# Will this change to a Trainium2 kernel pass its check?

The kernel runs 3 model parts in a row (internlm, longf, tinymoe) on the 8 cores of one Trainium2 chip. It is written with Tile and Bass and kept as a source tree under src/, which a build step joins into one file. The check builds it, runs it in the instruction-level simulator with the race detector on, and compares the outputs with a reference. The source before the change passes.

## The change

~~~diff
--- a/src/longf/handover.py
+++ b/src/longf/handover.py
@@ -1,6 +1,6 @@
 from src.common.exchange import send_all
 from src.common.routes import order, rank
-from src.internlm.config import tile_of
+from src.internlm.config import UNITS, tile_of
 from src.longf.config import HALO, LOCAL_TILE, LOCAL_TOKEN, MATES, X_IN, X_OUT
 def tile(k, arm, j):
     g, t, s, me = k.nc.gpsimd, k.t, k.s, rank(arm)
@@ -20,6 +20,8 @@
         g.wait_ge(getattr(s, f"x2r{l}"), X_IN)
     l, lo = divmod(LOCAL_TOKEN[me], 128)
     g.tensor_copy(t.lown, t.lx[:, l, :, lo : lo + 64]).then_inc(s.xl, 1)
+def mix_out_sp(k, _):
+    k.nc.sync.wait_ge(k.s.me, UNITS)
 def part_out_sp(k, _):
     k.nc.sync.wait_ge(k.s.pc, 2)
 def halo_out_sp(k, _):
--- a/src/order/attention.py
+++ b/src/order/attention.py
@@ -85,17 +85,16 @@
     heads.pe(k, 4)
     attend.mix_pe(k, 6)
     attend.mix_pe(k, 7)
-    output.next_pe(k, 2, 3, [(s.ve, 4), (s.rp, 4)])
     attend.scores_pe(k, 8)
-    attend.scores_pe(k, 9, [(s.pc, 1)])
-    k.nc.tensor.wait_ge(s.ex, 9)
-    warm.pe(k, 2, 0)
+    attend.scores_pe(k, 9)
+    output.next_pe(k, 2, 0, [(s.ex, 9)])
     attend.turn_pe(k, 8)
     attend.turn_pe(k, 9)
     output.add_pe(k, 0, 5)
     output.add_pe(k, 1, 6)
     attend.mix_pe(k, 8)
     attend.mix_pe(k, 9)
+    k.nc.tensor.wait_ge(s.pc, 1)
     warm.pe(k, 4, 0)
     lproject.pe(k, 0, 0, (s.yb0, 2))
     lproject.pe(k, 1, 1, (s.ex, 10))
@@ -112,9 +111,9 @@
     heads.pe(k, 4)
     attend.mix_pe(k, 6)
     attend.mix_pe(k, 7)
-    output.next_pe(k, 0, 5, [(s.pc, 1)])
     attend.scores_pe(k, 8)
     attend.scores_pe(k, 9)
+    output.next_pe(k, 0, 5, [(s.pc, 1)])
     k.nc.tensor.wait_ge(s.ex, 9)
     warm.pe(k, 2, 0)
     attend.turn_pe(k, 8)
@@ -219,10 +218,10 @@
 def first_dve(k):
     attend.mixed_dve(k, 6)
     attend.mixed_dve(k, 7)
-    output.part_dve(k, 0, 3)
     attend.max_dve(k, 8)
     attend.max_dve(k, 9)
     attend.weigh(k, 8)
+    output.part_dve(k, 0, 0)
     attend.weigh(k, 9)
     output.next_dve(k, 0, 5)
     output.next_dve(k, 1, 6)
--- a/src/order/experts.py
+++ b/src/order/experts.py
@@ -3,7 +3,7 @@
 from src.longf import finish
 from src.tinymoe import down, enter, experts, plan, reduce
 def sp(k):
-    k.stream.window = 4
+    k.stream.window = plan.LONG
     plan.load_pieces(k, 9, 15)
 def pe(k):
     enter.spread_pe(k)
--- a/src/order/longf.py
+++ b/src/order/longf.py
@@ -5,15 +5,15 @@
 from src.tinymoe import gates
 from src.tinymoe import plan as mplan
 def sp(k):
-    k.stream.window = 2
     small = plan.small(k) + mplan.small(k)
     for c in range(12):
         plan.load_rows(k, *(("wo2", c, c + 1) if c < 6 else ("wu", c - 6, c - 5)))
         for part in small[c : c + 1] if c < 11 else small[c:]:
             k.stream.start(*part)
+    mix, part, halo, x = handover.mix_out_sp, handover.part_out_sp, handover.halo_out_sp, handover.out_sp
     mplan.run(k, *(
-        [(1, 0, 2), handover.part_out_sp, "full", (1, 2, 6), ("wd", 0, 6)],
-        [(1, 0, 1), handover.halo_out_sp, "full", (1, 1, 5), handover.out_sp, (1, 5, 6), ("wd", 0, 6), (2, 0, 2)],
+        [(1, 0, 4), mix, (1, 4, 6), ("wd", 0, 2), part, ("wd", 2, 6), (2, 0, 4)],
+        [(1, 0, 4), halo, (1, 4, 6), ("wd", 0, 2), x, ("wd", 2, 6), (2, 0, 5)],
     ))
 def pe(k):
     fill = [(b, lo, lo + 4) for b in range(4) for lo in (0, 4)]
--- a/src/order/mlp.py
+++ b/src/order/mlp.py
@@ -10,8 +10,8 @@
 def sp(k):
     mix, rows, part = scatter.out_sp, mlp.out_sp, parts.out_sp
     mplan.run(k, *(
-        [mix, "full", (2, 0, 6), rows, (3, 0, 6), (4, 0, 6), part, (5, 0, 5), enter.sent_sp, (5, 5, 6), (6, 0, 6), (7, 0, 6), (8, 0, 6)],
-        [mix, "full", (2, 2, 6), (3, 0, 2), rows, (3, 2, 6), (4, 0, 6), (5, 0, 3), part, (5, 3, 6), (6, 0, 6), (7, 0, 6), (8, 0, 6)],
+        [mix, (2, 4, 6), (3, 0, 5), rows, (3, 5, 6), (4, 0, 6), (5, 0, 6), part, "long", (6, 0, 3), (7, 0, 1), enter.sent_sp, (7, 1, 4), (8, 0, 3)],
+        [mix, (2, 5, 6), (3, 0, 6), rows, (4, 0, 6), (5, 0, 6), "long", (6, 0, 1), part, (6, 1, 3), (7, 0, 4), (8, 0, 3)],
     ))
 def pe(k):
     output.begin_pe(k)
--- a/src/tinymoe/plan.py
+++ b/src/tinymoe/plan.py
@@ -1,6 +1,6 @@
 from src.common.arena import LAST, R1, R2, R4, SLOTS
 from src.common.routes import IDS, rank
-from src.common.stream import RING, SHORT
+from src.common.stream import SHORT
 from src.common.types import BF, F32
 from src.internlm.config import MATES, MIX_OUT, PART_OUT, TILES, UNITS
 from src.internlm.norm import there
@@ -18,7 +18,7 @@
 LOCAL = "gp gq rq xs hp hw hr hs mg mu sl sb hd dw yy pd pa sm su".split()
 REMOTE = [*(f"x5r{r}" for r in range(3)), "x6r0", "x6r1", "x7r"]
 SENT = ["x5s", "x6s", "x7s"]
-EARLY = 9
+EARLY, LONG = 6, 4
 def room(k, j):
     s = k.s
     if j >= len(SLOTS):
@@ -60,10 +60,8 @@
     for arm in k.nc.sync.switch_core_id(n=IDS):
         k.stream.window = window
         for step in halves[rank(arm) // MATES]:
-            if step == "full":
-                k.stream.window = RING
-            elif step == "slow":
-                k.stream.window = 2
+            if step == "long":
+                k.stream.window = LONG
             elif isinstance(step, tuple):
                 (load_parts if isinstance(step[0], int) else load_rows)(k, *step)
             else:
~~~

## Review

The diff sets EARLY to 6 and LONG to 4 in src/tinymoe/plan.py and drops the "full" and "slow" steps. The question is which waits room and load_parts place before each weight load, and what EARLY and window decide there.

~~~text
$ cat -n src/tinymoe/plan.py | sed -n '1,80p'
1	from src.common.arena import LAST, R1, R2, R4, SLOTS
2	from src.common.routes import IDS, rank
3	from src.common.stream import RING, SHORT
4	from src.common.types import BF, F32
5	from src.internlm.config import MATES, MIX_OUT, PART_OUT, TILES, UNITS
6	from src.internlm.norm import there
7	from src.longf.config import X_OUT
8	from src.longf.plan import load_rows
9	from src.tinymoe.config import CHUNKS, PIECES
10	PLACES = {
11	    "h": (R1 + 41600, (128, 3, 12, 32), BF), "y2": (R2 + 28288, (96, 1536), BF), "part": (R2 + 3712, (128, 12, 96), BF),
12	    "sg": (R2 + 19072, (128, 2, 4, 96), F32), "hid3": (R2 + 12928, (128, 2, 4, 96), BF),
13	    "got": (R4, (128, 8, 96), BF), "goth": (R4 + 1536, (64, 8, 96), BF), "gm": (R4 + 6400, (128, 12), BF), "gt": (R4 + 6432, (96, 5), BF),
14	    "gtf": (R4 + 6464, (96, 5), F32), "gb": (R4 + 6496, (128, 5, 96), F32), "xn": (R4 + 8416, (128, 384), BF), "hown": (R4 + 9184, (64, 12, 32), BF), "hx": (R2 + 32128, (64, 3, 12, 32), BF),
15	    "tb": (R4 + 9952, (96, 192), BF), "onesf": (LAST, (64, 64), F32), "pickr": (LAST + 256, (64, 32), F32), "picked": (LAST + 384, (64, 12, 32), BF), "diag": (R2 + 19072, (96, 5, 96), BF),
16	    **{f"piece{j}": (SLOTS[j % len(SLOTS)], (128, 4, 1536) if kind == "down" else (128, 12, 512), BF) for j, (kind, _) in enumerate(PIECES)},
17	}
18	LOCAL = "gp gq rq xs hp hw hr hs mg mu sl sb hd dw yy pd pa sm su".split()
19	REMOTE = [*(f"x5r{r}" for r in range(3)), "x6r0", "x6r1", "x7r"]
20	SENT = ["x5s", "x6s", "x7s"]
21	EARLY = 9
22	def room(k, j):
23	    s = k.s
24	    if j >= len(SLOTS):
25	        return [(s.mg, 1), (s.mu, 1), (s.mg, 2)][j - len(SLOTS) : j - len(SLOTS) + 1]
26	    zone_a = [(s.tx, 2 * TILES), (s.sq, there(TILES - 1)), (s.acc, TILES)]
27	    units = [(s.pv, UNITS)]
28	    sends = [(s.nt, 2), (s.x1s, MIX_OUT), (s.x1ps, PART_OUT), (s.x2s, X_OUT)]
29	    return [[(s.tx, 6), (s.sq, 9)], [], zone_a, zone_a, units, units, [(s.lo, 1)], [(s.oo, 3)], [(s.oo, 3)], [(s.up, 3)], [(s.dn, 2), (s.yp, 2)], sends][j]
30	def small(k):
31	    parts = [(k.t.gt, k.ins["tinymoe_gates"][:]), (k.t.gm, k.ins["tinymoe_g_m"].rearrange("(p c) -> p c", c=CHUNKS))]
32	    return [(*k.stream.book(name, 1), *part) for name, part in zip(("gates", "gm"), parts)]
33	def parts_of(k, j):
34	    kind, e = PIECES[j]
35	    dst, src = getattr(k.t, f"piece{j}"), k.ins["tinymoe_w_" + kind][e]
36	    if kind == "down":
37	        src, step = src.rearrange("(f p) n -> p f n", p=128), 1
38	    else:
39	        src, step = src.rearrange("(p c) n -> p c n", c=CHUNKS), 2 if j < EARLY else 4
40	    return [(dst[:, c : c + step], src[:, c : c + step]) for c in range(0, dst.shape[1], step)]
41	def load_parts(k, j, lo, hi):
42	    name, parts = f"piece{j}", parts_of(k, j)
43	    if lo == 0:
44	        for sem, value in room(k, j):
45	            k.nc.sync.wait_ge(sem, value)
46	        if name not in k.stream.numbers:
47	            k.stream.book(name, len(parts))
48	    for n, part in list(zip(k.stream.numbers[name], parts))[lo:hi]:
49	        k.stream.start(n, *part, SHORT if j < EARLY else None)
50	def load_pieces(k, lo, hi):
51	    for j in range(lo, hi):
52	        load_parts(k, j, 0, CHUNKS)
53	def run(k, *halves):
54	    for j in dict.fromkeys(j for half in halves for j, *_ in (step for step in half if isinstance(step, tuple))):
55	        if isinstance(j, int) and f"piece{j}" not in k.stream.numbers:
56	            k.stream.book(f"piece{j}", len(parts_of(k, j)))
57	        elif not isinstance(j, int) and j not in k.stream.numbers:
58	            k.stream.book(j, 6)
59	    window = k.stream.window
60	    for arm in k.nc.sync.switch_core_id(n=IDS):
61	        k.stream.window = window
62	        for step in halves[rank(arm) // MATES]:
63	            if step == "full":
64	                k.stream.window = RING
65	            elif step == "slow":
66	                k.stream.window = 2
67	            elif isinstance(step, tuple):
68	                (load_parts if isinstance(step[0], int) else load_rows)(k, *step)
69	            else:
70	                step(k, rank(arm))
~~~

plan.py shows gate and up pieces from EARLY on split into steps of 4, so fewer parts, room waits only when lo is 0, and window and SHORT going to k.stream. From its import at line 3, the question is how src/common/stream.py uses numbers, window, SHORT and RING, and how readers wait.

~~~text
$ cat -n src/common/stream.py | sed -n '1,80p'
1	from math import prod
2	RING, SHORT, BIG = 16, 1024, 2**15
3	class Stream:
4	    def __init__(self, nc, tc):
5	        self.nc, self.ring = nc, [tc.alloc_semaphore(f"ring{n}") for n in range(RING)]
6	        self.numbers, self.next, self.window, self.big = {}, 0, RING, set()
7	    def book(self, name, count):
8	        assert name not in self.numbers, name
9	        self.numbers[name] = range(self.next, self.next + count)
10	        self.next += count
11	        return self.numbers[name]
12	    def start(self, n, dst, src, cut=None):
13	        if n >= RING:
14	            self.there(self.nc.sync, n - RING)
15	        if prod(dst.shape) >= BIG:
16	            earlier = sorted(m for m in self.big if m < n)
17	            if self.window < RING and len(earlier) >= self.window:
18	                self.there(self.nc.sync, earlier[-self.window])
19	            self.big.add(n)
20	        self.nc.sync.dma_start(dst, src, max_dma_last_dim=cut).then_inc(self.ring[n % RING], 16)
21	    def load(self, name, *parts, cut=None):
22	        for n, (dst, src) in zip(self.book(name, len(parts)), parts):
23	            self.start(n, dst, src, cut)
24	    def wait(self, engine, *names):
25	        for name in names:
26	            for part in range(len(self.numbers[name])):
27	                self.wait_part(engine, name, part)
28	    def wait_part(self, engine, name, part):
29	        self.there(engine, self.numbers[name][part])
30	    def there(self, engine, n):
31	        engine.wait_ge(self.ring[n % RING], 16 * (n // RING + 1))
~~~

The diff edits src/longf/handover.py. The question is what the new mix_out_sp and the older part_out_sp, halo_out_sp and out_sp do on sync.

~~~text
$ cat -n src/longf/handover.py | sed -n '1,60p'
1	from src.common.exchange import send_all
2	from src.common.routes import order, rank
3	from src.internlm.config import tile_of
4	from src.longf.config import HALO, LOCAL_TILE, LOCAL_TOKEN, MATES, X_IN, X_OUT
5	def tile(k, arm, j):
6	    g, t, s, me = k.nc.gpsimd, k.t, k.s, rank(arm)
7	    g.wait_ge(s.yb0, j + 1)
8	    l, m, lo = LOCAL_TILE[me // MATES][tile_of(me // MATES, j)], me % MATES, 64 * (me % 2)
9	    parts = [(t.lx[:, l, m], t.yT[:, j, 0], 0), (t.lx[lo : lo + 64, l, 4 + m // 2], t.yT[0:64, j, 1], lo)]
10	    send_all(g, arm, {peer: parts for peer in order(me)[::2]}, getattr(s, f"x2r{l}"), s.x2s)
11	def halo(k, arm, n):
12	    g, t, s, me = k.nc.gpsimd, k.t, k.s, rank(arm)
13	    g.wait_ge(s.ld, n)
14	    g.wait_ge(s.la, n)
15	    inner = [(t.kk[:, 0, 256:384], t.kk[:, 0, 128:256], 0), (t.kk[0:64, 1, 256:384], t.kk[0:64, 1, 128:256], 0), (t.vv[:, 2], t.vv[:, 1], 0)]
16	    send_all(g, arm, {me ^ 4: inner}, s.x2h, s.x2hs)
17	def own(k, arm):
18	    g, t, s, me = k.nc.gpsimd, k.t, k.s, rank(arm)
19	    for l in range(2):
20	        g.wait_ge(getattr(s, f"x2r{l}"), X_IN)
21	    l, lo = divmod(LOCAL_TOKEN[me], 128)
22	    g.tensor_copy(t.lown, t.lx[:, l, :, lo : lo + 64]).then_inc(s.xl, 1)
23	def part_out_sp(k, _):
24	    k.nc.sync.wait_ge(k.s.pc, 2)
25	def halo_out_sp(k, _):
26	    k.nc.sync.wait_ge(k.s.ld, 1)
27	    k.nc.sync.wait_ge(k.s.la, 1)
28	def out_sp(k, _):
29	    k.nc.sync.wait_ge(k.s.yb0, 2)
30	def sent_sp(k):
31	    k.nc.sync.wait_ge(k.s.x2s, X_OUT)
32	    k.nc.sync.wait_ge(k.s.x2hs, HALO)
~~~

Lines 26 to 29 of stream.py show readers waiting by name and part, and with EARLY at 6 the step in plan.py line 39 cuts the gate and up pieces among 6 to 8 differently. The question is which lines over src/ take PIECES, EARLY, piece names, wait_part or parts_of and so depend on the part count.

~~~text
$ grep -rnE 'PIECES|EARLY|piece|wait_part|parts_of|\bpc\b|\bs\.me\b|handover\.(mix|part)|wait_pieces' src
src/tinymoe/gates.py:16:    pe.wait_ge(s.me, FIRST_UNIT + UNITS)
src/tinymoe/down.py:1:from src.tinymoe.config import BLOCKS, EXPERTS, GROUPS, PIECES, TOKENS
src/tinymoe/down.py:8:    pe, t, s, j = k.nc.tensor, k.t, k.s, PIECES.index(("down", e))
src/tinymoe/down.py:21:            k.stream.wait_part(pe, f"piece{j}", f)
src/tinymoe/down.py:24:                w = getattr(t, f"piece{j}")[:, f, 128 * b : 128 * b + 128]
src/tinymoe/experts.py:2:from src.tinymoe.config import BLOCKS, CHUNKS, PIECES, SOURCES, TOKENS
src/tinymoe/experts.py:7:    pe, t, s, j = k.nc.tensor, k.t, k.s, PIECES.index((kind, e))
src/tinymoe/experts.py:13:    w, acc = getattr(t, f"piece{j}"), rows(k, kind, e)
src/tinymoe/experts.py:14:    parts = len(k.stream.numbers[f"piece{j}"])
src/tinymoe/experts.py:16:        k.stream.wait_part(pe, f"piece{j}", n)
src/tinymoe/config.py:11:PIECES = [("gate", 0), ("up", 0), ("gate", 1), ("up", 1), ("down", 0), ("gate", 2), ("up", 2), ("down", 1),
src/tinymoe/plan.py:9:from src.tinymoe.config import CHUNKS, PIECES
src/tinymoe/plan.py:16:    **{f"piece{j}": (SLOTS[j % len(SLOTS)], (128, 4, 1536) if kind == "down" else (128, 12, 512), BF) for j, (kind, _) in enumerate(PIECES)},
src/tinymoe/plan.py:21:EARLY = 9
src/tinymoe/plan.py:33:def parts_of(k, j):
src/tinymoe/plan.py:34:    kind, e = PIECES[j]
src/tinymoe/plan.py:35:    dst, src = getattr(k.t, f"piece{j}"), k.ins["tinymoe_w_" + kind][e]
src/tinymoe/plan.py:39:        src, step = src.rearrange("(p c) n -> p c n", c=CHUNKS), 2 if j < EARLY else 4
src/tinymoe/plan.py:42:    name, parts = f"piece{j}", parts_of(k, j)
src/tinymoe/plan.py:49:        k.stream.start(n, *part, SHORT if j < EARLY else None)
src/tinymoe/plan.py:50:def load_pieces(k, lo, hi):
src/tinymoe/plan.py:55:        if isinstance(j, int) and f"piece{j}" not in k.stream.numbers:
src/tinymoe/plan.py:56:            k.stream.book(f"piece{j}", len(parts_of(k, j)))
src/internlm/output.py:25:    k.nc.vector.tensor_copy(k.t.pf[:, j, 0:2].rearrange("p b t -> p (b t)"), k.bank[bank][:, 0:256]).then_inc(k.s.pc, 1)
src/internlm/output.py:33:        for sem, value in ((s.te, UNITS), (s.pc, 2), (s.yb0, 2)):
src/internlm/project.py:15:                k.stream.wait_part(pe, w, c // 8)
src/internlm/plan.py:19:LOCAL = "idl con sq tx xe acc rp ra ve kt ke sc mx ex rc nm nw pt te pv me pp pc ob yb0 oo ys yp nt nv".split()
src/internlm/attend.py:40:    free = [(k.s.ve, i + 1), *([(k.s.me, u)] if u else [])]
src/internlm/deliver.py:10:    pe.wait_ge(s.me, FIRST_UNIT + UNITS)
src/internlm/gather.py:6:    g.wait_ge(s.me, GROUP * (ORDER.index(i) + 1))
src/internlm/gather.py:17:    k.nc.gpsimd.wait_ge(k.s.pc, j + 1)
src/common/stream.py:27:                self.wait_part(engine, name, part)
src/common/stream.py:28:    def wait_part(self, engine, name, part):
src/common/exchange.py:13:    pieces = [(p, visits[p][n]) for n in range(max(map(len, visits.values()))) for p in sorted(visits) if n < len(visits[p])]
src/common/exchange.py:15:        mine = pieces[e::engines]
src/common/exchange.py:17:        yield [piece for _, piece in mine[first:] + mine[:first]]
src/common/exchange.py:24:            for engine, pieces in zip(engines, dealt(moves[peer], len(engines), rank(arm), rows)):
src/common/exchange.py:25:                pieces = [([in_], [Dst(out, rid=rid, pnc=pid, write_sem=recv)]) for out, in_ in pieces]
src/common/exchange.py:26:                transfers.append(RemoteDMATransfer(dma_engine_mask=1 << engine, pieces=pieces))
src/common/softmax.py:63:    copy(dst, mix).then_inc(k.s.me, 1)
(50 lines in all)
~~~

The diff shows the new sync step as a wait on me of UNITS, with no transfer; the grep shows down.py and experts.py as the piece readers. The attention.py hunk moves next_pe and part_dve from bank 3 to bank 0. The question is what the two PE orders hold around it.

~~~text
$ cat -n src/order/attention.py | sed -n '44,122p'
44	    attend.scores_pe(k, 0)
45	    attend.scores_pe(k, 1)
46	    project.pe(k, 2, 12, 16)
47	    project.pe(k, 3, 0, 4)
48	    attend.turn_pe(k, 0)
49	    project.pe(k, 3, 4, 6)
50	    attend.turn_pe(k, 1)
51	    attend.mix_pe(k, 0)
52	    project.pe(k, 3, 6, 9)
53	    heads.pe(k, 2)
54	    attend.mix_pe(k, 1)
55	    project.pe(k, 3, 9, 12)
56	    attend.scores_pe(k, 2)
57	    attend.scores_pe(k, 3)
58	    project.pe(k, 3, 12, 16)
59	    attend.turn_pe(k, 2)
60	    turn.pe(k, 4)
61	    attend.turn_pe(k, 3)
62	    attend.mix_pe(k, 2)
63	    heads.pe(k, 3)
64	    attend.mix_pe(k, 3)
65	    attend.scores_pe(k, 4)
66	    attend.scores_pe(k, 5)
67	    project.pe(k, 4, 0, 5)
68	    attend.turn_pe(k, 4)
69	    project.pe(k, 4, 5, 7)
70	    attend.turn_pe(k, 5)
71	    attend.mix_pe(k, 4)
72	    project.pe(k, 4, 7, 8)
73	    attend.mix_pe(k, 5)
74	    attend.scores_pe(k, 6)
75	    attend.scores_pe(k, 7)
76	    project.pe(k, 4, 8, 16)
77	    by_half(k, k.nc.tensor, first_pe, second_pe)
78	def first_pe(k):
79	    s = k.s
80	    k.stream.wait(k.nc.tensor, "xo", "wo")
81	    output.next_pe(k, 0, 5, [(s.ex, 5)])
82	    attend.turn_pe(k, 6)
83	    output.next_pe(k, 1, 6, [(s.ex, 6)])
84	    attend.turn_pe(k, 7)
85	    heads.pe(k, 4)
86	    attend.mix_pe(k, 6)
87	    attend.mix_pe(k, 7)
88	    output.next_pe(k, 2, 3, [(s.ve, 4), (s.rp, 4)])
89	    attend.scores_pe(k, 8)
90	    attend.scores_pe(k, 9, [(s.pc, 1)])
91	    k.nc.tensor.wait_ge(s.ex, 9)
92	    warm.pe(k, 2, 0)
93	    attend.turn_pe(k, 8)
94	    attend.turn_pe(k, 9)
95	    output.add_pe(k, 0, 5)
96	    output.add_pe(k, 1, 6)
97	    attend.mix_pe(k, 8)
98	    attend.mix_pe(k, 9)
99	    warm.pe(k, 4, 0)
100	    lproject.pe(k, 0, 0, (s.yb0, 2))
101	    lproject.pe(k, 1, 1, (s.ex, 10))
102	    output.next_pe(k, 3, 1, [(s.te, 10)])
103	    for u in (10, 11, 12):
104	        lattend.scores_pe(k, u)
105	def second_pe(k):
106	    s = k.s
107	    k.stream.wait(k.nc.tensor, "xo", "wo")
108	    output.next_pe(k, 2, 5, [(s.ex, 5)])
109	    attend.turn_pe(k, 6)
110	    output.next_pe(k, 3, 6, [(s.ex, 6)])
111	    attend.turn_pe(k, 7)
112	    heads.pe(k, 4)
113	    attend.mix_pe(k, 6)
114	    attend.mix_pe(k, 7)
115	    output.next_pe(k, 0, 5, [(s.pc, 1)])
116	    attend.scores_pe(k, 8)
117	    attend.scores_pe(k, 9)
118	    k.nc.tensor.wait_ge(s.ex, 9)
119	    warm.pe(k, 2, 0)
120	    attend.turn_pe(k, 8)
121	    attend.turn_pe(k, 9)
122	    attend.mix_pe(k, 8)
~~~

attention.py shows that next_pe used bank 3 with scores_pe 9 guarded by pc of 1, and that warm.pe and lproject.pe follow. The grep shows free waits at src/internlm/attend.py line 40. The question is which banks scores_pe, turn_pe and mix_pe take for units 8 and 9, with which waits.

~~~text
$ cat -n src/internlm/attend.py | sed -n '1,75p'
1	from src.common import softmax
2	from src.internlm.config import GROUP, ORDER, TILES
3	def where(k, u):
4	    i, g = ORDER[u // GROUP], u % GROUP
5	    if i == 0:
6	        return i, g, 128, k.bank[0][:, 128 * g : 128 * g + 128], k.bank16[4]
7	    if i < TILES - 1:
8	        return i, g, 128 * (i + 1), k.bank[5 + g], k.bank16[4]
9	    two = k.every[:, 0:2] if g == 0 else k.every[:, 2:4]
10	    return i, g, 640, two.rearrange("p b n -> p (b n)"), k.bank16[1 if g else 4]
11	def both(engine, u, sem):
12	    if ORDER[u // GROUP] == 0:
13	        engine.wait_ge(sem, (u | 1) + 1)
14	def scores_pe(k, u, more=()):
15	    i, g, n, s, _ = where(k, u)
16	    free = [*more] if g else [(k.s.ke, i + 1)]
17	    if i == 0:
18	        free += [(k.s.xe, 2 * TILES)]
19	    elif i < TILES - 1:
20	        free += [(k.s.ex, u - 1)] if u >= GROUP else []
21	    else:
22	        free += [(k.s.ve, TILES)] if g else [(k.s.ex, u)]
23	    q, keys = k.t.qkT[:, g, 128 * i : 128 * i + 128], k.t.qkT[:, 2]
24	    softmax.scores_pe(k, u, s, [(q, keys[:, lo : min(lo + 512, n)], lo) for lo in range(0, n, 512)], [(k.t.causal, n - 128)], free)
25	def max_dve(k, u):
26	    both(k.nc.vector, u, k.s.sc)
27	    softmax.max_dve(k, u, where(k, u)[3], where(k, u)[2])
28	def exp_act(k, u):
29	    both(k.nc.scalar, u, k.s.mx)
30	    softmax.exp_act(k, u, where(k, u)[3], where(k, u)[2])
31	def weigh(k, u):
32	    softmax.weigh(k, u, where(k, u)[2])
33	def turn_pe(k, u):
34	    free = [(k.s.ex, 9)] if u == 9 else [(k.s.te, u), (k.s.ke, min(u // GROUP + 2, 4))]
35	    softmax.turn_pe(k, u, where(k, u)[2], where(k, u)[4], free)
36	def turned_act(k, u):
37	    softmax.turned(k, u, where(k, u)[2], where(k, u)[4], k.nc.scalar)
38	def mix_pe(k, u):
39	    i = ORDER[u // GROUP]
40	    free = [(k.s.ve, i + 1), *([(k.s.me, u)] if u else [])]
41	    softmax.mix_pe(k, u, k.bank[7][:, 0:128], [k.t.v[:, j] for j in range(i + 1)], free)
42	def mixed_dve(k, u):
43	    i, g = ORDER[u // GROUP], u % GROUP
44	    softmax.mixed(k, u, k.bank[7][:, 0:128], k.t.mine[:, i, 128 * g : 128 * g + 128], k.nc.vector)
~~~

attend.py shows unit 8 in every[:, 0:2] and unit 9 in every[:, 2:4] of width 640, with turns on bank 4 and bank 1, so next_pe on bank 0 waits for ex of 9. The question is where part_dve, max_dve, weigh and next_dve stand in both halves against the PE order.

~~~text
$ cat -n src/order/attention.py | sed -n '206,262p'
206	    attend.max_dve(k, 5)
207	    attend.weigh(k, 4)
208	    attend.weigh(k, 5)
209	    turn.dve(k, 4, 1)
210	    attend.mixed_dve(k, 4)
211	    attend.mixed_dve(k, 5)
212	    attend.max_dve(k, 6)
213	    attend.max_dve(k, 7)
214	    attend.weigh(k, 6)
215	    attend.weigh(k, 7)
216	    project.products_dve(k, 4)
217	    project.sums(k, 4, 1, k.nc.vector)
218	    by_half(k, k.nc.vector, first_dve, second_dve)
219	def first_dve(k):
220	    attend.mixed_dve(k, 6)
221	    attend.mixed_dve(k, 7)
222	    output.part_dve(k, 0, 3)
223	    attend.max_dve(k, 8)
224	    attend.max_dve(k, 9)
225	    attend.weigh(k, 8)
226	    attend.weigh(k, 9)
227	    output.next_dve(k, 0, 5)
228	    output.next_dve(k, 1, 6)
229	    attend.mixed_dve(k, 8)
230	    attend.mixed_dve(k, 9)
231	    lproject.dve(k, 0, 0)
232	    lproject.dve(k, 1, 1)
233	    output.part_dve(k, 1, 1)
234	    for u in (10, 11):
235	        lattend.max_dve(k, u)
236	def second_dve(k):
237	    output.part_dve(k, 0, 5)
238	    output.part_dve(k, 1, 6)
239	    attend.mixed_dve(k, 6)
240	    attend.mixed_dve(k, 7)
241	    attend.max_dve(k, 8)
242	    attend.max_dve(k, 9)
243	    attend.weigh(k, 8)
244	    attend.weigh(k, 9)
245	    attend.mixed_dve(k, 8)
246	    attend.mixed_dve(k, 9)
247	    output.next_dve(k, 0, 5)
248	    lproject.dve(k, 0, 1)
249	    output.next_dve(k, 1, 1)
250	    lproject.dve(k, 1, 0)
251	    for u in (10, 11):
252	        lattend.max_dve(k, u)
253	def pool(k):
254	    consts.pool(k)
255	    for i in range(2):
256	        for half in range(2):
257	            project.sums(k, i, half, k.nc.gpsimd)
258	    for arm in k.nc.gpsimd.switch_core_id(n=IDS):
259	        attend.weigh(k, 0)
260	        for half in range(2):
261	            project.sums(k, 2, half, k.nc.gpsimd)
262	        gather.tile(k, arm, 1)
~~~

The DVE orders show first_dve reaching part_dve between mixed_dve and max_dve before the change, and weigh 8 standing ahead of it after. plan.py line 9 takes PIECES from src/tinymoe/config.py. The question is which kind each of pieces 6 to 8 is, since the diff loads 3 or 4 parts of them.

~~~text
$ cat -n src/tinymoe/config.py | sed -n '1,20p'
1	WIDTH, FEATURES, TOKENS = 1536, 512, 96
2	EXPERTS = 5
3	CHUNKS = 12
4	BLOCKS = 4
5	SOURCES, ROWS = 3, 32
6	HALF = 384
7	SLICE = 192
8	GROUPS = (3, 2, 1, 0)
9	ROWS_IN, ROWS_OUT = 2, 8 * 2
10	SUM_IN, SUM_OUT = 4 * 4, 8 * 4
11	PIECES = [("gate", 0), ("up", 0), ("gate", 1), ("up", 1), ("down", 0), ("gate", 2), ("up", 2), ("down", 1),
12	          ("gate", 3), ("up", 3), ("down", 2), ("gate", 4), ("up", 4), ("down", 3), ("down", 4)]
~~~

config.py lines 11 and 12 make 6 an up, 7 a down and 8 a gate: 3, 4 and 3 parts, equal to the loads. Pieces 2 and 3 now load more bytes before mix and rows. The question is where SLOTS puts pieces, which other tiles are placed there, and how part_dve waits.

~~~text
$ grep -rnE 'SLOTS =|^R[0-9], |^R[0-9] =|^[A-Z0-9, ]+ = .*(SLOTS|R1|LAST)|\((R[0-9]|LAST|SLOTS\[[0-9]+\]|ZONE[A-Z_]*|[A-Z][A-Z0-9_]*)( \+ [0-9]+)?, \([0-9]|step = |for n in range\(parts\)|parts =|for c in range\(.*parts|def (next_pe|part_dve|sent_sp|out_sp|load_rows)|\.pp, |there\(' src
src/tinymoe/experts.py:14:    parts = len(k.stream.numbers[f"piece{j}"])
src/tinymoe/experts.py:15:    for n in range(parts):
src/tinymoe/experts.py:18:            for c in range(CHUNKS // parts * n, CHUNKS // parts * (n + 1)):
src/tinymoe/plan.py:11:    "h": (R1 + 41600, (128, 3, 12, 32), BF), "y2": (R2 + 28288, (96, 1536), BF), "part": (R2 + 3712, (128, 12, 96), BF),
src/tinymoe/plan.py:12:    "sg": (R2 + 19072, (128, 2, 4, 96), F32), "hid3": (R2 + 12928, (128, 2, 4, 96), BF),
src/tinymoe/plan.py:13:    "got": (R4, (128, 8, 96), BF), "goth": (R4 + 1536, (64, 8, 96), BF), "gm": (R4 + 6400, (128, 12), BF), "gt": (R4 + 6432, (96, 5), BF),
src/tinymoe/plan.py:14:    "gtf": (R4 + 6464, (96, 5), F32), "gb": (R4 + 6496, (128, 5, 96), F32), "xn": (R4 + 8416, (128, 384), BF), "hown": (R4 + 9184, (64, 12, 32), BF), "hx": (R2 + 32128, (64, 3, 12, 32), BF),
src/tinymoe/plan.py:15:    "tb": (R4 + 9952, (96, 192), BF), "onesf": (LAST, (64, 64), F32), "pickr": (LAST + 256, (64, 32), F32), "picked": (LAST + 384, (64, 12, 32), BF), "diag": (R2 + 19072, (96, 5, 96), BF),
src/tinymoe/plan.py:26:    zone_a = [(s.tx, 2 * TILES), (s.sq, there(TILES - 1)), (s.acc, TILES)]
src/tinymoe/plan.py:31:    parts = [(k.t.gt, k.ins["tinymoe_gates"][:]), (k.t.gm, k.ins["tinymoe_g_m"].rearrange("(p c) -> p c", c=CHUNKS))]
src/tinymoe/plan.py:37:        src, step = src.rearrange("(f p) n -> p f n", p=128), 1
src/tinymoe/plan.py:39:        src, step = src.rearrange("(p c) n -> p c n", c=CHUNKS), 2 if j < EARLY else 4
src/tinymoe/plan.py:42:    name, parts = f"piece{j}", parts_of(k, j)
src/tinymoe/enter.py:44:def sent_sp(k, me):
src/internlm/norm.py:7:def there(i):
src/internlm/output.py:7:def next_pe(k, slot, bank, free):
src/internlm/output.py:18:        last.then_inc(s.pp, 1)
src/internlm/output.py:23:def part_dve(k, j, bank):
src/internlm/output.py:24:    k.nc.vector.wait_ge(k.s.pp, j + 1)
src/internlm/project.py:27:    dve.wait_ge(k.s.sq, there(i))
src/internlm/project.py:43:    a.wait_ge(k.s.sq, there(i))
src/internlm/plan.py:7:    "gain": (R1, (128, 16), BF), "cs": (R1 + 32, (128, 2, 5, 64), BF), "ssq": (R1 + 1312, (128, 8), F32), "rms": (R1 + 1344, (128, 8), F32),
src/internlm/plan.py:8:    "lnv": (R1 + 1376, (128, 8), F32), "stat": (R1 + 1408, (128, 16, 4), F32), "rot": (R1 + 1664, (128, 2, 4, 3, 64), F32),
src/internlm/plan.py:9:    "qk": (R1 + 7808, (128, 2, 3, 128), BF), "qkT": (R1 + 9344, (128, 3, 640), BF), "v": (R1 + 13184, (128, 5, 128), BF), "hT": (R1 + 14464, (128, 2, 16, 128), BF),
src/internlm/plan.py:10:    "p": (R1 + 22656, (128, 2, 640), BF), "pn": (R1 + 25216, (128, 2, 640), BF), "pT": (R1 + 27776, (128, 2, 640), BF),
src/internlm/plan.py:11:    "mine": (R1 + 30336, (128, 5, 256), BF), "xo": (R1 + 32896, (128, 2, 512), BF), "xo0": (R1 + 34944, (64, 512), BF),
src/internlm/plan.py:12:    "yT": (R1 + 36992, (128, 2, 4, 128), BF), "yT0": (R1 + 39040, (128, 4, 64), BF), "yn": (R1 + 39552, (128, 2, 512), BF), "yn0": (R1 + 38528, (64, 512), BF),
src/internlm/plan.py:13:    "junk": (R4, (128, 2048), BF),
src/internlm/plan.py:14:    "x": (A, (128, 5, 2048), BF), "wq": (A + 20480, (128, 16, 256), BF), "wk": (A + 28672, (128, 16, 128), BF), "wv": (A + 32768, (128, 16, 128), BF),
src/internlm/plan.py:15:    "wo": (W, (128, 8, 512), BF), "mixT": (W + 8192, (128, 5, 4, 2, 128), BF),
src/internlm/plan.py:16:    "pf": (B + 3 * PIECE, (128, 2, 4, 128), BF), "pr": (R4 + 4096, (128, 2, 4, 128), BF), "pf0": (R1 + 35968, (128, 4, 64), BF), "pr0": (R1 + 36480, (128, 4, 64), BF),
src/internlm/plan.py:17:    "own": (C + 34560, (128, 2, 2, 128), F32), "own0": (R1 + 26240, (128, 4, 64), F32),
src/internlm/gather.py:12:        parts = [(part(to, h, n), part(mine, h, n0), 0) for h in range(GROUP) for n, n0 in enumerate((die, 1 - die))]
src/internlm/gather.py:14:        parts = [(to.rearrange("e h t -> e (h t)"), t.mine[:, i], 0)]
src/common/arena.py:3:R1 = CONST + 3136
src/common/arena.py:4:R2 = R1 + 43904
src/common/arena.py:5:R4 = R2 + 41504
src/common/arena.py:12:SLOTS = [A, B, A + PIECE, A + 2 * PIECE, R1 + 1664, R1 + 13952, C, B + PIECE, B + 2 * PIECE, C + PIECE, C + 2 * PIECE, R1 + 26240]
src/common/stream.py:14:            self.there(self.nc.sync, n - RING)
src/common/stream.py:18:                self.there(self.nc.sync, earlier[-self.window])
(67 lines in all)
~~~

The grep gave SLOTS in arena.py line 12 and part_dve waiting on pp, but its 40 of 67 lines stopped before longf's plan; sent_sp and load_rows bodies remain unseen. The question is where the longf tiles lie in R1, A, B, C and W against slots 1, 3 and 5.

~~~text
$ grep -rnE . src/longf/plan.py
1:from src.common.arena import C, R2
2:from src.common.stream import SHORT
3:from src.common.types import BF, F32
4:from src.longf.config import B_3, B_K, B_Q, B_V, HALF, QUARTER
5:PLACES = {
6:    "q": (R2, (128, 2, 256), BF), "kk": (R2 + 1024, (128, 2, 384), BF), "vv": (R2 + 2560, (128, 3, 192), BF),
7:    "lx": (R2 + 3712, (128, 2, 6, 128), BF), "p2": (R2 + 6784, (128, 2, 384), BF), "lown": (R2 + 8320, (128, 6, 64), BF), "lmix": (R2 + 9088, (64, 3, 256), BF),
8:    "mixo": (R2 + 10624, (128, 6, 64), BF), "tmp": (R2 + 11392, (128, 384), F32), "x1": (R2 + 12928, (128, 384), F32),
9:    "x1b": (R2 + 14464, (128, 384), BF), "x1T": (R2 + 15232, (128, 3, 2, 64), BF), "xg": (R2 + 16000, (128, 4, 3, 2, 64), BF), "hid": (R2 + 19072, (128, 6, 256), BF),
10:    "part2": (R2 + 22144, (128, 2, 768), BF), "w3": (R2 + 22144, (128, 6, 128), BF), "pn2": (R2 + 25216, (128, 2, 384), BF), "pT2": (R2 + 26752, (128, 2, 384), BF), "got2": (R2 + 28288, (128, 4, 384), BF), "x1l": (R2 + 31360, (128, 384), BF),
11:    "y1b": (R2 + 34432, (128, 384), BF), "rows": (R2 + 35200, (128, 1536), BF), "vec": (R2 + 38272, (128, 4, 384), BF),
12:    "bn": (R2 + 41408, (128, 6), F32), "mv": (R2 + 41440, (128, 2), F32),
13:    "ln": (R2 + 41472, (128, 8), F32),
14:    "wq2": (C, (128, 6, 192), BF), "wk2": (C + 2304, (128, 6, 192), BF), "wv2": (C + 4608, (128, 6, 192), BF), "wo2": (C + 6912, (128, 6, 768), BF),
15:    "wu": (C + 16128, (128, 6, 768), BF), "wd": (C + 25344, (128, 6, 768), BF),
16:}
17:LOCAL = "lk lq ld la xl wj lo st pr rs ct xb xf xt xv up ge dn dc dd zz yb".split()
18:REMOTE = ["x2r0", "x2r1", "x2h", *(f"x{n}{r}" for n in ("3r", "4r", "4b") for r in range(4)), "y1r"]
19:SENT = ["x2s", "x2hs", "x3s", "x4s", "x4bs", "y1s"]
20:def heads(k):
21:    loads = []
22:    for dst, n in ((k.t.wk2, "w_k"), (k.t.wq2, "w_q"), (k.t.wv2, "w_v")):
23:        rows = k.ins["longf_" + n].rearrange("(m r) n -> r m n", r=QUARTER)
24:        parts = [(dst[:, 0:4], rows[0:128]), *((dst[64 * a : 64 * a + 64, 4:6], rows[128:QUARTER, a::2]) for a in range(2))]
25:        loads += [(j, *part) for j, part in zip(k.stream.book("heads_" + n, len(parts)), parts)]
26:    return loads
27:def load_biases(k):
28:    row = lambda n, lo, hi: k.ins["longf_" + n][lo:hi].unsqueeze(0)
29:    parts = ((B_V, "b_v", 0, 192), (B_Q, "b_q", 0, 192), (B_K, "b_k", 0, 128), (B_3 + 64, "b_k", 128, 192))
30:    k.stream.load("biases", *((k.t.rows[64:65, at : at + hi - lo], row(n, lo, hi)) for at, n, lo, hi in parts))
31:def small(k):
32:    row = lambda n, lo, hi: k.ins["longf_" + n][lo:hi].unsqueeze(0)
33:    half = lambda n, h: row(n, HALF * h, HALF * h + HALF).to_broadcast([64, HALF])
34:    names = {"bo": [(k.t.rows[0:1, 768:1536], row("b_o", 0, 768))]}
35:    names["vec"] = [(k.t.vec[64 * h : 64 * h + 64, j], half(n, h)) for j, n in enumerate(("g_a", "b_a", "g_m", "b_m")) for h in range(2)]
36:    names |= {n: [(k.t.rows[part : part + 1, 0:768], row(bias, 0, 768))] for n, bias, part in (("bup", "b_up", 0), ("bdown", "b_down", 32))}
37:    return [(j, *part) for name, parts in names.items() for j, part in zip(k.stream.book(name, len(parts)), parts)]
38:def load_rows(k, name, lo=0, hi=6):
39:    dst, source = {"wo2": (k.t.wo2, "w_o"), "wu": (k.t.wu, "w_up"), "wd": (k.t.wd, "w_down")}[name]
40:    src = k.ins["longf_" + source].rearrange("(c p) n -> p c n", p=128)
(44 lines in all)
~~~

longf/plan.py puts wd at C + 25344 and shows wq2, wk2, wv2 and the start of wo2 in slot 6; load_rows' last four lines are still unread. Slot 1 at B, whose room is empty, now takes four parts with no room wait. The question is where A, B, C and W start, who increments acc, lo, oo, pv, pp, and whether "slow" or "full" is used elsewhere.

~~~text
$ grep -rnE '"(slow|full)"|^(A|B|C|W|PIECE|CONST|LAST)(,| =).*|mplan\.run|plan\.run|then_inc\((k\.)?s\.(lo|oo|acc|pv|pp|ex|yb0|ke|sq|tx|ve), |window = ' src
src/tinymoe/plan.py:59:    window = k.stream.window
src/tinymoe/plan.py:61:        k.stream.window = window
src/tinymoe/plan.py:63:            if step == "full":
src/tinymoe/plan.py:64:                k.stream.window = RING
src/tinymoe/plan.py:65:            elif step == "slow":
src/tinymoe/plan.py:66:                k.stream.window = 2
src/internlm/turn.py:14:        last.then_inc(k.s.tx, 1)
src/internlm/norm.py:6:LAST = TILES - 1
src/internlm/norm.py:22:    a.activation(t.junk[:, HALF * h : HALF * h + HALF], t.x[:, LAST, HALF * h : HALF * h + HALF], ACT.Square, accum_out=t.ssq[:, LAST + h : LAST + h + 1]).then_inc(k.s.sq, 1)
src/internlm/output.py:18:        last.then_inc(s.pp, 1)
src/internlm/output.py:28:    k.nc.vector.tensor_copy(k.t.yT[:, j, 0:2].rearrange("p b t -> p (b t)"), k.bank[bank][:, 0:256]).then_inc(k.s.yb0, 1)
src/internlm/output.py:39:            last.then_inc(s.oo, 1)
src/internlm/output.py:55:        last.then_inc(k.s.oo, 1)
src/internlm/project.py:20:        last.then_inc(k.s.acc, 1)
src/internlm/project.py:45:    a.activation(t.v[:, i], k.bank[2 + i % 2][:, 384:512], ACT.Copy, scale=t.rms[:, i : i + 1]).then_inc(k.s.ve, 1)
src/internlm/plan.py:5:W = B + PIECE
src/internlm/heads.py:3:LAST = TILES - 1
src/internlm/heads.py:23:    a.copy(t.qkT[:, 2, 128 * i : 128 * i + 128], rows[:, 2]).then_inc(k.s.ke, 1)
src/common/arena.py:2:CONST = 16512
src/common/arena.py:6:A = R4 + 10336
src/common/arena.py:7:PIECE = 12288
src/common/arena.py:8:B = A + 3 * PIECE
src/common/arena.py:9:C = B + 38912
src/common/arena.py:10:LAST = C + 3 * PIECE
src/common/softmax.py:27:    act.activation(ring(k, "p", u, n), s[:, 0:n], ACT.Exp, bias=k.t.stat[:, u, 0:1], accum_out=k.t.stat[:, u, 1:2]).then_inc(k.s.ex, 1)
src/common/softmax.py:59:    accumulate(pe, mix, ((v, weights[:, 128 * j : 128 * j + 128]) for j, v in enumerate(values))).then_inc(k.s.pv, 1)
src/order/experts.py:6:    k.stream.window = 4
src/order/longf.py:8:    k.stream.window = 2
src/order/longf.py:14:    mplan.run(k, *(
src/order/longf.py:15:        [(1, 0, 2), handover.part_out_sp, "full", (1, 2, 6), ("wd", 0, 6)],
src/order/longf.py:16:        [(1, 0, 1), handover.halo_out_sp, "full", (1, 1, 5), handover.out_sp, (1, 5, 6), ("wd", 0, 6), (2, 0, 2)],
src/order/mlp.py:12:    mplan.run(k, *(
src/order/mlp.py:13:        [mix, "full", (2, 0, 6), rows, (3, 0, 6), (4, 0, 6), part, (5, 0, 5), enter.sent_sp, (5, 5, 6), (6, 0, 6), (7, 0, 6), (8, 0, 6)],
src/order/mlp.py:14:        [mix, "full", (2, 2, 6), (3, 0, 2), rows, (3, 2, 6), (4, 0, 6), (5, 0, 3), part, (5, 3, 6), (6, 0, 6), (7, 0, 6), (8, 0, 6)],
src/longf/output.py:26:    last.then_inc(s.lo, 1)
~~~

arena.py sets B = A + 3 * PIECE and C = B + 38912, and src/internlm/plan.py sets W = B + PIECE, so none of the internlm and longf placements seen meets slot 1; "slow" or "full" stands in the changed files alone. Slot 5 covers the end of v, hT, p and the start of pn. The question is which lines still read slots 2, 3 and 5's tiles, and whether softmax's ring turns to p2.

~~~text
$ grep -rnE 'def ring|return getattr|getattr\(k\.t, (name|f"\{?name)|\bt\.(hT|qkT|wq|wk|wv|x|p|pn|pT|v)\b|matmul\(k\.bank|"pn"|"pT"|if slot|s\.pp' src
src/tinymoe/gates.py:17:    pe.matmul(k.bank[7][:, 0 : EXPERTS * TOKENS], t.ones[0:TOKENS, :], t.diag.rearrange("t e u -> t (e u)"), start=True, stop=True).then_inc(s.gq, 1)
src/tinymoe/enter.py:13:    k.nc.tensor.matmul(k.bank[4][:, 388:389], k.t.pair, k.t.ln[:, 4:5], start=True, stop=True).then_inc(k.s.rq, 1)
src/tinymoe/enter.py:60:        pe.matmul(k.bank[5 + r][:, 0 : ROWS * CHUNKS], t.rep[0:64, :], t.hx[:, r], start=True, stop=True).then_inc(s.hr, 1)
src/internlm/turn.py:8:    chunks = t.x[:, i].rearrange("t (p c) -> t c p", c=CHUNKS)
src/internlm/turn.py:23:    dve.tensor_tensor(t.hT[:, i % 2, 8 * b : 8 * b + 8], k.bank16[b].rearrange("p (c t) -> p c t", c=8), gain, ALU.mult).then_inc(k.s.xe, 1)
src/internlm/norm.py:14:    a.activation(t.junk, t.x[:, i], ACT.Square, accum_out=t.ssq[:, i : i + 1]).then_inc(sq, 1)
src/internlm/norm.py:22:    a.activation(t.junk[:, HALF * h : HALF * h + HALF], t.x[:, LAST, HALF * h : HALF * h + HALF], ACT.Square, accum_out=t.ssq[:, LAST + h : LAST + h + 1]).then_inc(k.s.sq, 1)
src/internlm/output.py:18:        last.then_inc(s.pp, 1)
src/internlm/output.py:22:    k.nc.tensor.matmul(k.bank[bank][:, 0:256], k.t.ident, part, start=False, stop=True, skip_group_check=True).then_inc(k.s.ob, 1)
src/internlm/output.py:24:    k.nc.vector.wait_ge(k.s.pp, j + 1)
src/internlm/project.py:18:            last = pe.matmul(acc[:, a:b], t.hT[:, i % 2, c], getattr(t, w)[:, c], start=c == 0 and w == "wk", stop=c == CHUNKS - 1, skip_group_check=True)
src/internlm/project.py:45:    a.activation(t.v[:, i], k.bank[2 + i % 2][:, 384:512], ACT.Copy, scale=t.rms[:, i : i + 1]).then_inc(k.s.ve, 1)
src/internlm/plan.py:10:    "p": (R1 + 22656, (128, 2, 640), BF), "pn": (R1 + 25216, (128, 2, 640), BF), "pT": (R1 + 27776, (128, 2, 640), BF),
src/internlm/plan.py:23:    return k.t.x[:, i], k.ins["internlm_x"][128 * i : 128 * i + 128, :]
src/internlm/plan.py:36:    load("wq", half(t.wq, "w_q", 0), half(t.wq, "w_q", 1))
src/internlm/attend.py:23:    q, keys = k.t.qkT[:, g, 128 * i : 128 * i + 128], k.t.qkT[:, 2]
src/internlm/attend.py:41:    softmax.mix_pe(k, u, k.bank[7][:, 0:128], [k.t.v[:, j] for j in range(i + 1)], free)
src/internlm/heads.py:22:    a.activation(t.qkT[:, 0:2, 128 * i : 128 * i + 128], rows[:, 0:2], ACT.Copy, scale=SCALE)
src/internlm/heads.py:23:    a.copy(t.qkT[:, 2, 128 * i : 128 * i + 128], rows[:, 2]).then_inc(k.s.ke, 1)
src/internlm/gather.py:10:    if slot == TILE0:
src/common/warm.py:5:        k.nc.tensor.matmul(k.bank[bank], k.t.ones, rows, start=True, stop=True)
src/common/warm.py:9:        k.nc.tensor.matmul(k.bank[bank], k.t.ident, rows, start=True, stop=True)
src/common/softmax.py:5:def ring(k, name, u, n):
src/common/softmax.py:6:    return getattr(k.t, name if u < SECOND else name + "2")[:, u % 2, 0:n]
src/common/softmax.py:38:    engine.tensor_scalar(ring(k, "pn", u, n), ring(k, "p", u, n), k.t.stat[:, u, 2:3], None, ALU.mult).then_inc(nm, 1)
src/common/softmax.py:45:        last = pe.transpose(bank[:, lo : lo + 128], ring(k, "pn", u, n)[:, lo : lo + 128], k.t.ident)
src/common/softmax.py:52:    copy(ring(k, "pT", u, n), bank[:, 0:n]).then_inc(k.s.te, 1)
src/common/softmax.py:58:    weights = ring(k, "pT", u, 128 * len(values))
~~~

The grep showed softmax.ring choosing p2, pn2 and pT2 from SECOND on, and hT, wq, wk and wv read in project.py; warm.py reads rows whose source was not printed. Unread remain sent_sp's body, load_rows' tail and the parts waits. The question is whether the changed kernel passes.

## Verdict

1. The change moves a partial product from bank 3 to bank 0, loads weights earlier and cuts pieces 6 and 8 into three parts.
2. Bank 0: unit 8 scores lie in every[:, 0:2] (attend.py:9). next_pe now waits for ex 9; part_dve waits on pp and increments pc; PE waits for pc 1 before warm.pe(4, 0). Between them turns use banks 4 and 1, adds 5 and 6, mixes 7. Bank 3 loses its product, so scores 9 needs no pc, and keeps ve TILES, as in second_pe.
3. Order: next_pe needs max 8 through exp 8, and both precede part_dve, so no cycle appears there.
4. Parts: config.py:11-12 makes 6 up, 7 down, 8 gate: 3, 4, 3 parts, all loaded. experts.py:14-18 takes the part count; down keeps four. Booking is monotone.
5. Memory: slot 1 ends where W begins, and no internlm or longf placement printed meets it. Slot 2 keeps zone_a and follows me or yb0 waits. Slot 5 waits pv UNITS; hT, p and pn precede those mixes, and ring uses p2 later. In the second half piece 6 part 0 covers wq2 and most of wk2 behind lo.
6. Weighing most: piece 7 part 0 over wo ahead of sent_sp. room keeps oo 3; sent_sp's body and the last oo reader were not read, so this stays open, likely harmless. The kernel likely passes.

Forecast: passes.

## The check

~~~text
tile_stack_internlm_longf_tinymoe.py: 44 modules, 1878 lines
Relative error of output 0 in the simulator: 3.482e-03
Relative error of output 1 in the simulator: 5.736e-03
Relative error of output 2 in the simulator: 6.972e-03
1 passed
~~~

## What the pass rests on

The check passed with output errors of at most 6.972e-03. The wait on ex of 9 in next_pe(k, 2, 0) stands between unit 8's scores readers and the product written to bank 0. The question is how next_pe spends its free list and whether another wait there would still order it.

~~~text
$ cat -n src/internlm/output.py | sed -n '1,40p'
1	from src.common.matmul import accumulate
2	from src.common.types import ALU
3	from src.internlm.config import BLOCKS, FIRST, HEAD_CHUNKS, MIX_IN, OWN, PART_IN, TILE0, UNITS, block
4	def chunks(k, slot, b, tokens=slice(0, 128)):
5	    t = k.t
6	    return [(block(t.wo[:, c], b), t.mixT[:, slot, c // 2, c % 2, tokens]) for c in range(HEAD_CHUNKS)]
7	def next_pe(k, slot, bank, free):
8	    pe, t, s, own = k.nc.tensor, k.t, k.s, slot < OWN
9	    for sem, value in free:
10	        pe.wait_ge(sem, value)
11	    pe.wait_ge(getattr(s, f"x1t{slot}"), MIX_IN)
12	    for b in range(2):
13	        out = k.bank[bank][:, 128 * b : 128 * b + 128]
14	        if own:
15	            pe.matmul(out, block(t.xo[:, slot], b), t.ident, start=b == 0, stop=False, skip_group_check=True)
16	        last = accumulate(pe, out, chunks(k, slot, b), new=b == 0 and not own, done=not own)
17	    if not own:
18	        last.then_inc(s.pp, 1)
19	def add_pe(k, j, bank):
20	    k.nc.tensor.wait_ge(getattr(k.s, f"x1p{j}"), PART_IN)
21	    part = k.t.pr[:, j, 0:2].rearrange("p b t -> p (b t)")
22	    k.nc.tensor.matmul(k.bank[bank][:, 0:256], k.t.ident, part, start=False, stop=True, skip_group_check=True).then_inc(k.s.ob, 1)
23	def part_dve(k, j, bank):
24	    k.nc.vector.wait_ge(k.s.pp, j + 1)
25	    k.nc.vector.tensor_copy(k.t.pf[:, j, 0:2].rearrange("p b t -> p (b t)"), k.bank[bank][:, 0:256]).then_inc(k.s.pc, 1)
26	def next_dve(k, j, bank):
27	    k.nc.vector.wait_ge(k.s.ob, j + 1)
28	    k.nc.vector.tensor_copy(k.t.yT[:, j, 0:2].rearrange("p b t -> p (b t)"), k.bank[bank][:, 0:256]).then_inc(k.s.yb0, 1)
29	def first_pe(k, b, lo, hi):
30	    pe, t, s, y = k.nc.tensor, k.t, k.s, k.bank[1].rearrange("p (b t) -> p b t", b=BLOCKS)
31	    if b == lo == 0:
32	        pe.wait_ge(getattr(s, f"x1t{TILE0}"), MIX_IN)
33	        for sem, value in ((s.te, UNITS), (s.pc, 2), (s.yb0, 2)):
34	            pe.wait_ge(sem, value)
35	    accumulate(pe, y[:, b], chunks(k, TILE0, b)[lo:hi], new=b == lo == 0, done=False)
36	    if hi == HEAD_CHUNKS:
37	        last = pe.matmul(y[:, b, 0:FIRST], block(t.xo0, b), t.ident[0:FIRST, 0:FIRST], start=False, stop=b == BLOCKS - 1, skip_group_check=True)
38	        if b == BLOCKS - 1:
39	            last.then_inc(s.oo, 1)
40	def rest_block(k, b):
~~~

output.py lines 9 to 11 show that next_pe spends its free list as PE waits and otherwise waits just for x1t2, an arrival that the former order took before scores 8. The question is whether the ex of 9 wait alone keeps the slot 2 product off unit 8's scores in bank 0.

The ex wait of 9 guards bank 0: every[:, 0:2] holds unit 8's scores there until max_dve 8 and exp_act 8 have read them, and exp_act increments ex after its read. Without it PE runs next_pe(k, 2, 0) straight after scores_pe 9, and its wait on x1t2 says nothing of this core's exp 8. The matmuls of slot 2 should overwrite the first 256 columns of the scores while the vector or scalar engine may still read them, which nothing else orders.

~~~diff
--- a/src/order/attention.py
+++ b/src/order/attention.py
@@ -87,7 +87,7 @@
     attend.mix_pe(k, 7)
     attend.scores_pe(k, 8)
     attend.scores_pe(k, 9)
-    output.next_pe(k, 2, 0, [(s.ex, 9)])
+    output.next_pe(k, 2, 0, [])
     attend.turn_pe(k, 8)
     attend.turn_pe(k, 9)
     output.add_pe(k, 0, 5)
~~~

The build likely succeeds and the run should fail with a data race: the race detector should name the PE write of next_pe to bank 0 against the read of unit 8's scores by exp_act or max_dve.

~~~text
tile_stack_internlm_longf_tinymoe.py: 44 modules, 1878 lines
E   concourse.bass_interp.WorkerRaceCondition: Worker process crashed during simulation: 3 (exit code 1)
E   Worker 3 raised bass_rust.PsumBankConflict: PSUM bank conflict (core 2): DVE READ(banks) and the earlier PE WRITE(banks) both use PSUM bank 0, partitions 0-31, and nothing orders them: the earlier instruction is PE instruction #470 and engine DVE is only synchronized with PE instructions through #459. Two engines may not access one 2048-byte PSUM bank within the same 32-partition quadrant at the same time, reads included and whether or not their bytes overlap (here partitions 0-127 on PE and 0-127 on DVE): the bank is one single-ported RAM per partition and the hardware does not arbitrate. On trn2 the NEFF runs to completion and NRT reports TRAINIUM_NC_ERROR_TYPE_PSUM_COLLISION (NRT_EXEC_COMPLETED_WITH_ERR, code 1004), a colliding read can return corrupted data and a colliding Activation or DVE write is mostly dropped; measured for every pairing of a PE write, an Activation read or write and a DVE read or write in one block, clean across quadrants and across banks. Order the two with a semaphore wait, or put them on different banks. (neuron-cc's scheduler fences such pairs, in a 
E   Prior Instruction I-11924 :  PE Matmult out=[dt.float32@banks_set:[[4096, 128], [1, 128]]] in=[dt.bfloat16@timed_kernel/mixT_134_set+2944:[[5120, 128], [1, 128]], dt.bfloat16@timed_kernel/wo_133_set+3584:[[4096, 128], [1, 128]]] start_tensor_calc=False stop_tensor_calc=True tile_size=(128, 128) tile_position=(0, 0)  layer=timed_kernel
E   Current Instruction I-44032 : DVE TensorReduce wait:S[sc]>=9 out=[dt.float32@timed_kernel/stat_112_set+32:[[64, 128], [1, 1]]] in=[dt.float32@banks_set:[[4096, 128], [1, 640]]] op=AluOpType.max axis=AxisListType.X negate=True  update:S[mx]++1 layer=timed_kernel
E   Prior WRITE AP: PhysicalAccessPattern(ap=[[4096, 128], [1, 128]], offset=0, dtype=dt.float32, dynamic_ap_info=None, memref='banks', memsetref='banks_set', shape_register=None, bass_ap=None)
E   Current READ AP: PhysicalAccessPattern(ap=[[4096, 128], [1, 640]], offset=0, dtype=dt.float32, dynamic_ap_info=None, memref='banks', memsetref='banks_set', shape_register=None, bass_ap=None)
E   Prior Instruction Traceback:
E     File "test_sim_stack_internlm_longf_tinymoe.py", line 1161, in test_tile_stack_internlm_longf_tinymoe
E       _rtest()
E     File "test_sim_stack_internlm_longf_tinymoe.py", line 867, in test_tile_stack_internlm_longf_tinymoe
E       _ret = tile_stack_internlm_longf_tinymoe_kernel(tc, ins, outs)
E     File "src/main.py:45, in tile_stack_internlm_longf_tinymoe_kernel
E       section(k, name, programs, begun and getattr(k.s, begun), {n: getattr(k.s, sem) for n, sem in outputs.items()})
E     File "src/main.py:25, in section
E       program(k)
E     File "src/order/attention.py:77, in order_attention__pe
E       order_attention__by_half(k, k.nc.tensor, order_attention__first_pe, order_attention__second_pe)
E     File "src/order/attention.py:13, in order_attention__by_half
E       (first if common_routes__rank(arm) < internlm_config__MATES else second)(k)
E     File "src/order/attention.py:90, in order_attention__first_pe
E       internlm_output__next_pe(k, 2, 0, [])
E     File "src/internlm/output.py:16, in internlm_output__next_pe
E       last = common_matmul__accumulate(pe, out, internlm_output__chunks(k, slot, b), new=b == 0 and not own, done=not own)
E     File "src/common/matmul.py:4, in common_matmul__accumulate
E       last = pe.matmul(out, left, right, start=new and n == 0, stop=done and n == len(pairs) - 1, skip_group_check=True)
E   Current Instruction Traceback:
E     File "test_sim_stack_internlm_longf_tinymoe.py", line 1161, in test_tile_stack_internlm_longf_tinymoe
E       _rtest()
E     File "test_sim_stack_internlm_longf_tinymoe.py", line 867, in test_tile_stack_internlm_longf_tinymoe
E       _ret = tile_stack_internlm_longf_tinymoe_kernel(tc, ins, outs)
E     File "src/main.py:45, in tile_stack_internlm_longf_tinymoe_kernel
E       section(k, name, programs, begun and getattr(k.s, begun), {n: getattr(k.s, sem) for n, sem in outputs.items()})
E     File "src/main.py:25, in section
E       program(k)
E     File "src/order/attention.py:217, in order_attention__dve
E       order_attention__by_half(k, k.nc.vector, order_attention__first_dve, order_attention__second_dve)
E     File "src/order/attention.py:13, in order_attention__by_half
E       (first if common_routes__rank(arm) < internlm_config__MATES else second)(k)
E     File "src/order/attention.py:221, in order_attention__first_dve
E       internlm_attend__max_dve(k, 8)
E     File "src/internlm/attend.py:27, in internlm_attend__max_dve
E       common_softmax__max_dve(k, u, internlm_attend__where(k, u)[3], internlm_attend__where(k, u)[2])
E     File "src/common/softmax.py:21, in common_softmax__max_dve
E       k.nc.vector.tensor_reduce(k.t.stat[:, u, 0:1], s[:, 0:n], common_types__X, common_types__ALU.max, negate=True).then_inc(k.s.mx, 1)
1 failed
~~~

## Why

In first_pe of src/order/attention.py the slot 2 product now goes to bank 0, which holds part of unit 8's scores. next_pe waits for ex of 9 first; exp_act raises ex once per unit and takes as bias the stat column that max_dve writes. The changed kernel passed. With that wait removed, the run ended in WorkerRaceCondition, worker 3 raising PsumBankConflict: next_pe's matmul and max_dve 8's read of bank 0 had no order. The runs do not isolate the pc wait before warm.pe(4, 0), the earlier weight loads or the new part counts.

In first_pe, before and after the change, PE's first write to bank 0 after unit 8's scores stood behind ex of 9, and both versions passed; with that wait taken from next_pe, the run failed.

Read before the verdict: src/tinymoe/plan.py:1-80, src/common/stream.py:1-80, src/longf/handover.py:1-60, src/order/attention.py:44-122, src/internlm/attend.py:1-75, src/order/attention.py:206-262, src/tinymoe/config.py:1-20.
